# Will this change to a Trainium2 kernel pass its check?

The kernel runs 3 model parts in a row (gte, moonl, ernie) on the 8 cores of one Trainium2 chip. It is written with Tile and Bass and kept as a source tree under src/, which a build step joins into one file. The check builds it, runs it in the instruction-level simulator with the race detector on, and compares the outputs with a reference. The source before the change passes.

## The change

~~~diff
--- a/src/common/ctx.py
+++ b/src/common/ctx.py
@@ -1,4 +1,5 @@
 from concourse import mybir
+from src.common.home import only
 BF = mybir.dt.bfloat16
 F32 = mybir.dt.float32
 I32 = mybir.dt.int32
@@ -30,7 +31,7 @@
         self.stores.append(store)
     def store(self):
         while self.stores:
-            self.stores.pop(0)()
+            only(self, self.stores.pop(0))
     def mark(self, name):
         self.arena.passed.add(name)
         yield from ()
--- a/src/common/exchange.py
+++ b/src/common/exchange.py
@@ -1,5 +1,6 @@
 from math import prod
 from src.common.ctx import F32
+from src.common.home import send
 ALL = [list(range(8))]
 LATENCY = 3.2
 RATE, BESIDE = 400e3, 140e3
@@ -14,13 +15,12 @@
         inc = self.handle.remote_dma_broadcast_einops(out, mine, remote_sem=sem, **pattern)
         self.handle.wait_inc(sem, inc, acquire=[self.dest[name]])
         latency = LATENCY + prod(out.shape) * (4 if out.dtype == F32 else 2) / (RATE if self.cx.stream.held else BESIDE)
-        if "rows" not in name:
-            self.cx.stream.fence(self.dest[name], latency)
+        self.cx.stream.fence(self.dest[name], latency)
         return latency
     def gather(self, name, mine):
         return self._send(name, self.dest[name], mine, repeat="R p f -> S p R f")
     def scatter(self, name, mine):
         return self._send(name, self.dest[name], mine, rearrange="R p S f -> S p R f")
-    def gather_rows(self, name, mine):
-        return self._send(name, self.dest[name], mine, repeat="R p f -> S R p f")
+    def home(self, name, mine):
+        send(self.cx, self.handle, self.handle.sems[self.slot[name]], self.dest[name], mine)
 
--- /dev/null
+++ b/src/common/home.py
@@ -0,0 +1,19 @@
+from concourse import mybir
+from concourse.replica_groups import PhysicalAddress, get_dma_mask_from_physical, logical_to_physical_core_id
+NODE, CHIP = 128, 8
+def physical(logical):
+    return logical_to_physical_core_id(logical, 0, trn_type="TRN2")
+def send(cx, handle, sem, dest, mine):
+    for arm in cx.tc.SwitchCoreId([mybir.EngineType.Pool], n=NODE):
+        rank, first = arm.logical % CHIP, arm.logical - arm.logical % CHIP
+        to = physical(first)
+        at = PhysicalAddress.from_phys(to, node_id=0)
+        handle.remote_dma(dest[rank], mine, remote_sem=sem, pid=at.pnc, routing_id=at.rid, dma_engine_mask=get_dma_mask_from_physical(int(arm) % NODE, to))
+        if rank == 0:
+            total = sum(get_dma_mask_from_physical(physical(first + r), to).bit_count() for r in range(CHIP))
+            handle.wait_inc(sem, total, acquire=[dest])
+def only(cx, work):
+    for arm in cx.tc.SwitchCoreId([mybir.EngineType.SP], n=NODE):
+        if arm.logical % CHIP == 0:
+            work()
+
--- a/src/gte/out.py
+++ b/src/gte/out.py
@@ -13,8 +13,11 @@
     y, out = cx.t(f"g_y{s}"), cx.t(f"g_rows{s}")
     rows.turn(cx, s, [y[:, k, :] for k in range(6)], out[:])
     yield 0.4, 1.0
-    cx.xch.gather_rows(f"g_rowsg{s}", out[:])
+    cx.xch.home(f"g_rowsg{s}", out[:])
     got, y0 = cx.xch.dest[f"g_rowsg{s}"], cx.outs[0]
-    cx.later(lambda: cx.nc.sync.dma_start(out=y0[64 * c : 64 * c + 64, :].rearrange("(r a) f -> r a f", a=8), in_=got[:, 0:8, :], max_dma_last_dim=512))
-    cx.later(lambda: cx.nc.sync.dma_start(out=y0[128 + 256 * c : 384 + 256 * c, :].rearrange("(r a) f -> r a f", a=32), in_=got[:, 8:40, :], max_dma_last_dim=512))
+    first, rest = y0[64 * c : 64 * c + 64, :], y0[128 + 256 * c : 384 + 256 * c, :]
+    def out():
+        cx.nc.sync.dma_start(out=first.rearrange("(r a) f -> r a f", a=8), in_=got[:, 0:8, :], max_dma_last_dim=512)
+        cx.nc.sync.dma_start(out=rest.rearrange("(r a) f -> r a f", a=32), in_=got[:, 8:40, :], max_dma_last_dim=512)
+    cx.later(out)
 
--- a/src/moonl/out.py
+++ b/src/moonl/out.py
@@ -12,6 +12,7 @@
     y, out = cx.t(f"m_y{s}"), cx.t(f"m_rows{s}")
     rows.turn(cx, s, [y[:, k, :] for k in range(8)], out[:])
     yield 0.5, 1.3
-    cx.xch.gather_rows(f"m_rowsg{s}", out[:])
-    cx.later(lambda: cx.nc.sync.dma_start(out=cx.outs[1][256 * c : 256 * c + 256, :].rearrange("(r a) f -> r a f", a=32), in_=cx.xch.dest[f"m_rowsg{s}"], max_dma_last_dim=512))
+    cx.xch.home(f"m_rowsg{s}", out[:])
+    got, y1 = cx.xch.dest[f"m_rowsg{s}"], cx.outs[1][256 * c : 256 * c + 256, :]
+    cx.later(lambda: cx.nc.sync.dma_start(out=y1.rearrange("(r a) f -> r a f", a=32), in_=got, max_dma_last_dim=512))
 
~~~

## Review

The change replaces the gather of the gte and moonl output rows on every core by a send to one home core, and stores those rows only there. This look asks how src/common/exchange.py allocates its destinations, semaphores and handle before the change.

~~~text
$ cat -n src/common/exchange.py | sed -n '1,60p'
1	from math import prod
2	from src.common.ctx import F32
3	ALL = [list(range(8))]
4	LATENCY = 3.2
5	RATE, BESIDE = 400e3, 140e3
6	class Exchange:
7	    def __init__(self, cx, messages):
8	        self.cx, self.dest = cx, messages
9	        self.slot = {name: i for i, name in enumerate(messages)}
10	    def open(self):
11	        return self.cx.tc.collective(replica_groups=ALL, shared_outs=list(self.dest.values()), sems=len(self.slot))
12	    def _send(self, name, out, mine, **pattern):
13	        sem = self.handle.sems[self.slot[name]]
14	        inc = self.handle.remote_dma_broadcast_einops(out, mine, remote_sem=sem, **pattern)
15	        self.handle.wait_inc(sem, inc, acquire=[self.dest[name]])
16	        latency = LATENCY + prod(out.shape) * (4 if out.dtype == F32 else 2) / (RATE if self.cx.stream.held else BESIDE)
17	        if "rows" not in name:
18	            self.cx.stream.fence(self.dest[name], latency)
19	        return latency
20	    def gather(self, name, mine):
21	        return self._send(name, self.dest[name], mine, repeat="R p f -> S p R f")
22	    def scatter(self, name, mine):
23	        return self._send(name, self.dest[name], mine, rearrange="R p S f -> S p R f")
24	    def gather_rows(self, name, mine):
25	        return self._send(name, self.dest[name], mine, repeat="R p f -> S R p f")
~~~

The exchange holds one semaphore per message in one collective, and messages with "rows" in the name skip the stream fence. This look asks which lines of src/ declare, use or free the rows messages and which lines take the outputs.

~~~text
$ grep -rnE 'rowsg|_rows|outs\[|\.later\(|\.store\(|fence\(|xch\.' src
src/main.py:33:        with cx.xch.open() as cx.xch.handle, tc.manual_schedule():
src/gte/attn.py:44:    yield 0.15, 0.6 + SKEW + cx.xch.scatter("g_mixga", mixa[:])
src/gte/attn.py:58:    yield 0.15, 0.6 + SKEW + cx.xch.scatter("g_mixgb", mixb[:])
src/gte/plan.py:43:            (f"g_rows{s}", (40, 768), BF, "rows_a", "rows_a"),
src/gte/plan.py:53:        m[f"g_rowsg{s}"] = ((8, 40, 768), BF, None)
src/gte/ffn.py:21:    yield 0.0, 0.6 + cx.xch.scatter(f"g_partg{s}", part[:])
src/gte/loads.py:20:    cx.stream.want("g_wo0", lambda: out_rows(cx, 0))
src/gte/loads.py:21:    cx.stream.want("g_wo1", lambda: out_rows(cx, 1))
src/gte/loads.py:25:def out_rows(cx, odd):
src/gte/out.py:13:    y, out = cx.t(f"g_y{s}"), cx.t(f"g_rows{s}")
src/gte/out.py:16:    cx.xch.gather_rows(f"g_rowsg{s}", out[:])
src/gte/out.py:17:    got, y0 = cx.xch.dest[f"g_rowsg{s}"], cx.outs[0]
src/gte/out.py:18:    cx.later(lambda: cx.nc.sync.dma_start(out=y0[64 * c : 64 * c + 64, :].rearrange("(r a) f -> r a f", a=8), in_=got[:, 0:8, :], max_dma_last_dim=512))
src/gte/out.py:19:    cx.later(lambda: cx.nc.sync.dma_start(out=y0[128 + 256 * c : 384 + 256 * c, :].rearrange("(r a) f -> r a f", a=32), in_=got[:, 8:40, :], max_dma_last_dim=512))
src/gte/oproj.py:19:    yield 0.0, cx.xch.gather(f"g_xg{s}", x1[:].rearrange("p k t -> p (k t)"))
src/ernie/plan.py:38:        ("e_rows", (24, 1024), BF, "eu", "eu"),
src/ernie/ffn.py:21:    yield mm.cost(SEQS, 24), 0.3 + cx.xch.gather("e_yg", last[:])
src/ernie/qkv.py:7:    yield 0.0, 0.3 + cx.xch.gather("e_xg", out[:].rearrange("p k t -> p (k t)"))
src/ernie/out.py:6:    got, y, out = cx.t("e_yg"), cx.t("e_y"), cx.t("e_rows")
src/ernie/out.py:11:    cx.nc.sync.dma_start(out=cx.outs[2][:, :], in_=out[:])
src/ernie/oproj.py:13:    yield mm.cost(OWN, 32), 0.2 + cx.xch.gather("e_og", part[:])
src/moonl/latent.py:8:    cx.xch.gather(f"m_hg{s}", h[:].rearrange("p k t -> p (k t)"))
src/moonl/latent.py:24:    yield 0.0, 0.3 + cx.xch.gather(f"m_lg{s}", low[:].rearrange("p k t -> p (k t)"))
src/moonl/attn.py:30:    yield 0.1, 0.5 + cx.xch.scatter(f"m_mixg{s}", mix[:])
src/moonl/plan.py:40:            (f"m_rows{s}", (32, 1024), BF, "rows_b" if s == "a" else "mu_b", "mu_b"),
src/moonl/plan.py:51:        m[f"m_rowsg{s}"] = ((8, 32, 1024), BF, None)
src/moonl/ffn.py:14:    yield 0.0, 0.5 + cx.xch.scatter(f"m_partg{s}", part[:])
src/moonl/loads.py:7:        cx.stream.want_rows(n, cx.ins[w])
src/moonl/loads.py:11:    cx.stream.want("m_wd0", lambda: down_rows(cx))
src/moonl/loads.py:12:def down_rows(cx):
src/moonl/out.py:12:    y, out = cx.t(f"m_y{s}"), cx.t(f"m_rows{s}")
src/moonl/out.py:15:    cx.xch.gather_rows(f"m_rowsg{s}", out[:])
src/moonl/out.py:16:    cx.later(lambda: cx.nc.sync.dma_start(out=cx.outs[1][256 * c : 256 * c + 256, :].rearrange("(r a) f -> r a f", a=32), in_=cx.xch.dest[f"m_rowsg{s}"], max_dma_last_dim=512))
src/moonl/oproj.py:17:    yield 0.0, cx.xch.gather(f"m_h2g{s}", h2[:].rearrange("p k t -> p (k t)"))
src/schedule.py:54:    yield from stage("rows_" + s, *([g_out.store(cx, 0), g_out.store(cx, 1)] if c == 0 else [cx.after("mu_a"), m_out.store(cx, 0)]))
src/schedule.py:58:    yield from cx.stage("mu_b", m_out.run(cx, 1), cx.after("e_part"), m_out.store(cx, 1))
src/schedule.py:76:            cx.store()
src/schedule.py:93:    cx.store()
src/common/stream.py:25:    def want_rows(self, name, src):
src/common/stream.py:27:    def fence(self, dest, latency):
(46 lines in all)
~~~

src/main.py opens the collective with a manual schedule. This look asks where the libraries define SwitchCoreId, remote_dma, the mask function and the core id translation.

~~~text
$ grep -rnE 'SwitchCoreId|def remote_dma|def get_dma_mask_from_physical|def logical_to_physical_core_id|class PhysicalAddress|def from_phys|def wait_inc' lib/concourse
(library or docs, not printed)
~~~

The grep pointed to lib/concourse/tile.py, lines 663, 727, 756, 1108 and 2623, for wait_inc, remote_dma and SwitchCoreId. Open hazards: readers of outputs on other cores, the wait in one arm, the release of the sent rows tile, the increment count, and arms on Pool and SP. This look asks what the wait_inc text there says on arms and on acquired buffers.

~~~text
$ cat -n lib/concourse/tile.py | sed -n '720,799p'
(library or docs, not printed)
~~~

tile.py lets arms announce unlike totals on a slot: what depends on the wait from within its own arm is held to the total of that arm, and what comes behind the join to the highest total of any arm (756 to 760). This look asks how remote_dma in lib/concourse/tile.py, which the grep placed at line 1108, treats the destination, the semaphore and the source.

~~~text
$ cat -n lib/concourse/tile.py | sed -n '1100,1145p'
(library or docs, not printed)
~~~

Unless local_sem names one, Tile assigns a completion semaphore that releases the source (tile.py, 1121 to 1123). This look asks what SwitchCoreId at line 2623 of lib/concourse/tile.py demands.

~~~text
$ cat -n lib/concourse/tile.py | sed -n '2620,2699p'
(library or docs, not printed)
~~~

Accesses to this context's pool tiles, their dram_disjoint_views aside, stay ordered across arms (tile.py, 2651 to 2652). Which readers of outputs other cores have was not shown. This look asks which pages say on which core an output is read and compared, since the change writes y0 and y1 on home cores alone.

~~~text
$ grep -rnE '(every|each|all|first|one|core 0).{0,40}\boutputs?\b|output_shard|outputs? (of|on|from) (core|every|each|all)|replicated' docs
(library or docs, not printed)
~~~

docs/SKILL.md line 140 mentions the output check. This look asks how other kernels in the library count remote_dma arrivals.

~~~text
$ grep -rnE 'bit_count\(\)|dma_engine_mask.*(self|own)|def get_dma_mask|same core|to itself' lib/concourse
(library or docs, not printed)
~~~

Other kernels sum mask bits for arrivals. The earlier grep pointed to docs/SKILL.md line 140 for the output check. This look asks what that page says of the outputs.

~~~text
$ cat -n docs/SKILL.md | sed -n '136,160p'
(library or docs, not printed)
~~~

SKILL.md says that, where no initial_outs= is passed, bytes of an output left unwritten by the kernel read as 0xFF (143). Closed by lines read: unlike arm totals and the wait after the join (tile.py, 756 to 760), the release of the sent tile (1121 to 1123). Open: which cores' outputs are compared, the mask rule, a core's send to itself, switches inside the manual schedule. Does the changed kernel pass?

## Verdict

1. The change replaces the broadcast of g_rows and m_rows by one remote_dma per core to rank 0, and stores y0 and y1 on rank 0 alone.
2. Before, every core's wait_inc acquired its destination (src/common/exchange.py, 15) and the SP stores read it. Now the wait stands in the rank 0 arm on Pool; tile.py 756 to 760 lets arms announce different totals and makes a dependent behind the join wait for the highest of them. The SP store follows that join.
3. Count: each message has its own slot (exchange.py, 9 and 11). The total sums the mask bits of the eight senders; other library kernels sum mask bits too. The mask rule, a core's send to itself among its cases, was not read: open.
4. Reuse of g_rows and m_rows: no local_sem is passed, so Tile assigns a completion semaphore that releases the source (tile.py, 1121 to 1123), and accesses to this context's pool tiles, their dram_disjoint_views aside, stay ordered across arms (2651 to 2652).
5. Fence: rows messages skipped it before (exchange.py, 17), and home calls none.
6. Switches inside the manual schedule (src/main.py, 33) were not settled: open.
7. The risk that weighs most: cores other than rank 0 do not write y0 and y1, which there read 0xFF if the run passes no initial_outs=. No line read says whether those copies are compared; likely rank 0's copy decides, so the kernel likely passes.

Forecast: passes.

## The check

~~~text
tile_stack_gte_moonl_ernie.py: 46 modules, 1421 lines
Relative error of output 0 in the simulator: 3.766e-03
Relative error of output 1 in the simulator: 6.464e-03
Relative error of output 2 in the simulator: 7.955e-03
1 passed
~~~

## What the pass rests on

The check passed with relative errors between 3.766e-03 and 7.955e-03, so the unlike copies on other cores did not fail it; the message does not show why. This look asks on which lines of src/common/home.py the wait and its acquired buffer stand now.

~~~text
$ cat -n src/common/home.py | sed -n '1,19p'
1	from concourse import mybir
2	from concourse.replica_groups import PhysicalAddress, get_dma_mask_from_physical, logical_to_physical_core_id
3	NODE, CHIP = 128, 8
4	def physical(logical):
5	    return logical_to_physical_core_id(logical, 0, trn_type="TRN2")
6	def send(cx, handle, sem, dest, mine):
7	    for arm in cx.tc.SwitchCoreId([mybir.EngineType.Pool], n=NODE):
8	        rank, first = arm.logical % CHIP, arm.logical - arm.logical % CHIP
9	        to = physical(first)
10	        at = PhysicalAddress.from_phys(to, node_id=0)
11	        handle.remote_dma(dest[rank], mine, remote_sem=sem, pid=at.pnc, routing_id=at.rid, dma_engine_mask=get_dma_mask_from_physical(int(arm) % NODE, to))
12	        if rank == 0:
13	            total = sum(get_dma_mask_from_physical(physical(first + r), to).bit_count() for r in range(CHIP))
14	            handle.wait_inc(sem, total, acquire=[dest])
15	def only(cx, work):
16	    for arm in cx.tc.SwitchCoreId([mybir.EngineType.SP], n=NODE):
17	        if arm.logical % CHIP == 0:
18	            work()
~~~

This look asks how lib/concourse/tile.py, after line 797, passes the acquired buffers on.

~~~text
$ cat -n lib/concourse/tile.py | sed -n '796,850p'
(library or docs, not printed)
~~~

Line 14 of src/common/home.py waits with acquire=[dest] in the rank 0 arm alone; the lines after 797 of tile.py pass the buffers on and do not show whether a wait without any is accepted. The patch keeps the buffer and its count, but names the buffer in acquire_for_writing= instead of acquire=. Does the SP store of the gathered rows then read before the arrivals?

The acquire=[dest] on line 14 of src/common/home.py makes rank 0's later reads of the gathered rows wait for the arrivals of all eight senders; the stores in src/gte/out.py and src/moonl/out.py read that DRAM tensor. tile.py gives acquire_for_writing= to sources: buffers read by peers (through RDMA or from Shared HBM) or by a core's own local_sem= sends. Of that core's later accesses to such a buffer it makes the writes wait, not the reads (lines 742 to 744). With dest named there instead, the SP store likely has no order behind the sends into it. The switches, count and semaphore stay. The kernel should build, and rank 0's store should read rows that the peers have likely not yet written.

~~~diff
--- a/src/common/home.py
+++ b/src/common/home.py
@@ -11,7 +11,7 @@
         handle.remote_dma(dest[rank], mine, remote_sem=sem, pid=at.pnc, routing_id=at.rid, dma_engine_mask=get_dma_mask_from_physical(int(arm) % NODE, to))
         if rank == 0:
             total = sum(get_dma_mask_from_physical(physical(first + r), to).bit_count() for r in range(CHIP))
-            handle.wait_inc(sem, total, acquire=[dest])
+            handle.wait_inc(sem, total, acquire_for_writing=[dest])
 def only(cx, work):
     for arm in cx.tc.SwitchCoreId([mybir.EngineType.SP], n=NODE):
         if arm.logical % CHIP == 0:
~~~

The build should succeed and the run should fail on worker 1, core 0, at an SP store of a rows message: likely the race detector's RaceCondition, else a read of uninitialized bytes in the gathered rows.

~~~text
tile_stack_gte_moonl_ernie.py: 46 modules, 1421 lines
E   concourse.bass_interp.WorkerRaceCondition: Worker process crashed during simulation: 1 (exit code 1)
E   Worker 1 raised bass_rust.RaceCondition: Multi-core race on g_rowsga: prior op issued by core 0, current op issued by core 0 (detected on core 0)
E   READ(g_rowsga) without proper synchronization with prior op WRITE(g_rowsga) that updates collective_3_88 to 16, but this READ only waited on collective_3_88 >= 0. The current op is SDMA packets on HWDGE queue of SP (qSPDynamicHW) engines 0,1,2,3,4,5,6,7 (#133 on engine 0).
E   Prior Instruction I-2132 :  PL RemoteDMAHostgenTriggerAnt wait:S[monotonic_255]>=R[Pool_monotonic_255_cnt] out=[dt.bfloat16@g_rowsga_set:[[1, 1], [1, 30720]]] in=[dt.bfloat16@g_rowsa_2071_set:[[768, 40], [1, 768]]] local_sem_update=SyncUpdate(sync_type='semaphore', id=153, ant_name='DMAHOSTGEN1_88', update_mode='sem-add-imm', update_value=16, update_reg=None) dma_engine_masks=[65535] alu_ops=[0] n_srcs=[1] n_dsts=[1] dst_core_ids=[4] dst_routing_ids=[0] dst_write_sems=[128] dst_write_sem_names=['collective_3_88'] src_core_ids=[256] src_read_sems=[256] src_read_sem_names=['']  layer=timed_kernel
E   Current Instruction I-2498 :  SP DMACopy out=[dt.bfloat16@out_0_set:[[6144, 8], [256, 24], [1, 256]]] in=[dt.bfloat16@g_rowsga_set:[[30720, 8], [256, 24], [1, 256]]] queue=qSPDynamicHW mode=Copy oob_is_err=True cce_op=AluOpType.bypass single_packet=False ant_dge_precooked=False  update:S[DMAHW0_88]+=16 layer=timed_kernel
E   Prior WRITE AP: PhysicalAccessPattern(ap=[[1, 1], [1, 30720]], offset=0, dtype=dt.bfloat16, dynamic_ap_info=None, memref='g_rowsga', memsetref='g_rowsga_set', shape_register=None, bass_ap=None)
E   Current READ AP: PhysicalAccessPattern(ap=[[30720, 8], [256, 24], [1, 256]], offset=0, dtype=dt.bfloat16, dynamic_ap_info=None, memref='g_rowsga', memsetref='g_rowsga_set', shape_register=None, bass_ap=None)
E   Shadow view of prior WRITE:1427
E   Shadow view of current READ:1618
E   Prior Instruction Traceback:
E     File "test_sim_stack_gte_moonl_ernie.py", line 1161, in test_tile_stack_gte_moonl_ernie
E       _rtest()
E     File "test_sim_stack_gte_moonl_ernie.py", line 867, in test_tile_stack_gte_moonl_ernie
E       _ret = tile_stack_gte_moonl_ernie_kernel(tc, ins, outs)
E     File "src/main.py:34, in tile_stack_gte_moonl_ernie_kernel
E       schedule__run(cx)
E     File "src/schedule.py:84, in schedule__run
E       common_weave__weave([
E     File "src/common/weave.py:17, in common_weave__weave
E       step = next(lane, None)
E     File "src/common/weave.py:30, in common_weave__chain
E       yield from stage
E     File "src/schedule.py:54, in schedule__lane
E       yield from stage("rows_" + s, *([gte_out__store(cx, 0), gte_out__store(cx, 1)] if c == 0 else [cx.after("mu_a"), moonl_out__store(cx, 0)]))
E     File "src/common/ctx.py:27, in stage
E       yield from part
E     File "src/gte/out.py:16, in gte_out__store
E       cx.xch.home(f"g_rowsg{s}", out[:])
E     File "src/common/exchange.py:25, in home
E       common_home__send(self.cx, self.handle, self.handle.sems[self.slot[name]], self.dest[name], mine)
E     File "src/common/home.py:11, in common_home__send
E       handle.remote_dma(dest[rank], mine, remote_sem=sem, pid=at.pnc, routing_id=at.rid, dma_engine_mask=common_home__get_dma_mask_from_physical(int(arm) % common_home__NODE, to))
E     File "concourse/tile.py", line 1128, in remote_dma
E   Current Instruction Traceback:
E     File "test_sim_stack_gte_moonl_ernie.py", line 1161, in test_tile_stack_gte_moonl_ernie
E       _rtest()
E     File "test_sim_stack_gte_moonl_ernie.py", line 867, in test_tile_stack_gte_moonl_ernie
E       _ret = tile_stack_gte_moonl_ernie_kernel(tc, ins, outs)
E     File "src/main.py:34, in tile_stack_gte_moonl_ernie_kernel
...
E       work()
E     File "src/gte/out.py:20, in out
E       cx.nc.sync.dma_start(out=first.rearrange("(r a) f -> r a f", a=8), in_=got[:, 0:8, :], max_dma_last_dim=512)
E   caused by RuntimeError: in instruction I-2498: OpDebugInfo(OpDebugInfoData { op_name: None, tensorizer_id: None, filename: Some("tile_stack_gte_moonl_ernie.py"), lineno: Some(736), bass_funcname: Some("gte_out__store.<locals>.out"), kernel_name: Some("test_tile_stack_gte_moonl_ernie:timed_kernel"), 
1 failed
~~~

## Why

In src/common/home.py, line 14, the rank 0 arm calls wait_inc with acquire=[dest], which puts the SP store's read of the gathered rows behind the arrivals; the changed kernel passed. With acquire_for_writing=[dest] as the one difference, worker 1 raised RaceCondition: the SP DMA of src/gte/out.py, line 20, read g_rowsga having waited only for collective_3_88 >= 0, while core 0's own remote_dma into it updates that semaphore to 16. The report names one send and one store. The runs do not isolate the mask count, the switches, or why storing y0 and y1 on rank 0 alone sufficed. In these runs, stores of gathered rows passed where wait_inc named their source in acquire=, with the broadcast and with the send to rank 0, and one raced where acquire_for_writing= named it instead.

Read before the verdict: src/common/exchange.py:1-60, lib/concourse/tile.py:720-799, lib/concourse/tile.py:1100-1145, lib/concourse/tile.py:2620-2699, docs/SKILL.md:136-160.
